# Will this change to a Trainium2 kernel pass its check?

The kernel runs 4 model parts in a row (eva02, gmlpl, whispd, pythia410) on the 8 cores of one Trainium2 chip. It is written with Tile and Bass and kept as a source tree under src/, which a build step joins into one file. The check builds it, runs it in the instruction-level simulator with the race detector on, and compares the outputs with a reference. The source before the change passes.

## The change

~~~diff
--- a/src/eva02/load.py
+++ b/src/eva02/load.py
@@ -25,6 +25,10 @@
     whole("eva02.wo", ins["eva02_w_o"].rearrange("(k p) n -> p k n", p=128))
     for key in ("gate", "up"):
         whole("eva02.w" + key, ins[f"eva02_w_{key}"].rearrange("(p c) n -> p c n", c=CH))
+def later(kit):
+    def whole(name, src):
+        kit.stream.add(name, lambda: [(kit.buf(name)[:], src)])
+    ins = kit.ins
     kit.stream.add("gmlpl.wpos", lambda: [(kit.buf("gmlpl.wpos")[:], ins["gmlpl_w_pos0"].rearrange("(t p) s -> p t s", p=128))])
     src = ins["eva02_w_down"].rearrange("(k p) n -> p k n", p=HP)
     whole("eva02.wslice", src[:, :, bass.ds(kit.pid * 128, 128)])
--- a/src/eva02/plan.py
+++ b/src/eva02/plan.py
@@ -22,8 +22,8 @@
         ("v", (P, KT, P), BF16, "e.qkv", "e.attend"),
         ("wo", (P, CORES, D), BF16, "e.qkv", "e.mix"),
         *((f"w{n}", (P, CH, HT * HP), BF16, "e.qkv", "e.mlp") for n in ("gate", "up")),
-        *((f"wdown#{k}", (HP, 4, D), BF16, "e.qkv", "e.down") for k in range(2 * HT)),
-        ("wslice", (HP, HCH, P), BF16, "e.qkv", "e.mix"),
+        *((f"wdown#{k}", (HP, 4, D), BF16, "e.mix", "e.down") for k in range(2 * HT)),
+        ("wslice", (HP, HCH, P), BF16, "e.mix", "e.mix"),
         ("own12", (2, P), FP32, "e.mix", "e.mlp"),
         ("two12", (2, 2, P), BF16, "e.mix", "e.mlp"),
         ("s1", (OWN, D), FP32, "e.mix", "e.down"),
--- a/src/gmlpl/plan.py
+++ b/src/gmlpl/plan.py
@@ -23,12 +23,12 @@
 def bufs():
     c = LAST["c"]
     one = [
-        ("wu", (P, CH, CHANNELS), BF16, "e.mlp", c),
-        ("wv", (P, CH, CHANNELS), BF16, "e.mlp", c),
+        ("wu", (P, CH, CHANNELS), BF16, "g.in", c),
+        ("wv", (P, CH, CHANNELS), BF16, "g.in", c),
         ("wout", (P, M, D), BF16, "g.in", c),
         ("pick2", (OWN, 2, 96 + 84), BF16, "g.out", c),
         ("pick1", (OWN, 664), BF16, "g.out", c),
-        ("wpos", (P, 4, N), BF16, "e.qkv", "e.mix"),
+        ("wpos", (P, 4, N), BF16, "e.mix", "e.mix"),
         ("wT", (P, len(SOURCES), N), BF16, "e.mix", c),
         ("rs", (33, 2, N), BF16, "g.in", "g.in"),
         ("rsf", (33, N), FP32, "g.in", "g.in"),
--- a/src/pythia410/load.py
+++ b/src/pythia410/load.py
@@ -2,18 +2,19 @@
 def angles(kit):
     tile = kit.buf("pythia410.angle")
     return [(tile[:, i, :], kit.ins["pythia410_" + n][:, :].to_broadcast([B, ROT])) for i, n in enumerate(("cos", "sin"))]
+def cache(kit, n):
+    tile, src = kit.buf(f"pythia410.{n}raw"), kit.ins[f"pythia410_{n}_past"].rearrange("b h s e -> s b h e")
+    return [(tile[:, b : b + 12, 64 * h : 64 * h + 64], src[:, b : b + 12, h, :]) for b in range(0, B, 12) for h in range(2)]
+def keys(kit):
+    kit.stream.add("pythia410.kraw", lambda: cache(kit, "k"))
 def stream(kit):
     add, ins = kit.stream.add, kit.ins
-    def cache(n):
-        tile, src = kit.buf(f"pythia410.{n}raw"), ins[f"pythia410_{n}_past"].rearrange("b h s e -> s b h e")
-        return [(tile[:, b : b + 12, 64 * h : 64 * h + 64], src[:, b : b + 12, h, :]) for b in range(0, B, 12) for h in range(2)]
     def qkv():
         tile = kit.buf("pythia410.wqkv")
         return [(tile[:, :, i, :], ins["pythia410_w_" + n].rearrange("(p c) n -> p c n", c=CH)) for i, n in enumerate("qkv")]
     def whole(name, src):
         add("pythia410." + name, lambda: [(kit.buf("pythia410." + name)[:], src)])
-    add("pythia410.kraw", lambda: cache("k"))
-    add("pythia410.vraw", lambda: cache("v"))
+    add("pythia410.vraw", lambda: cache(kit, "v"))
     add("pythia410.wqkv", qkv)
     whole("wup", ins["pythia410_w_up"].rearrange("(p c) n -> p c n", c=CH))
     whole("wo", ins["pythia410_w_o"][:, :])
--- a/src/pythia410/plan.py
+++ b/src/pythia410/plan.py
@@ -16,10 +16,10 @@
 )
 def bufs():
     one = [
-        ("kraw", (P, B, P), BF16, "w.cross", "p.attend"),
+        ("kraw", (P, B, P), BF16, "e.mlp", "g.out"),
         ("vraw", (P, B, P), BF16, "w.cross", "p.attend"),
-        ("kT", (P, B, PAST + 1), BF16, "w.cross", "p.attend"),
-        ("qd", (P, B, B), BF16, "w.cross", "p.attend"),
+        ("kT", (P, B, PAST + 1), BF16, "e.down", "p.attend"),
+        ("qd", (P, B, B), BF16, "e.down", "p.attend"),
         ("wqkv", (P, CH, 3, P), BF16, "w.cross", "p.attend"),
         ("wo", (P, D), BF16, "w.mlp", "p.out"),
         ("wup", (P, CH, 512), BF16, "w.mlp", "p.out"),
--- a/src/schedule.py
+++ b/src/schedule.py
@@ -68,7 +68,7 @@
     kit.nc.gpsimd.memset(kit.buf("vec.rows")[:], 0.0)
     kit.stream.now(kit.nc.sync, ["vec.rows"], BLOCKS.moves(kit))
     e_load.owned(kit)
-    for load in (e_load.stream, w_load.source, g_load.stream, w_load.stream, p_load.stream):
+    for load in (e_load.stream, w_load.source, e_load.later, p_load.keys, g_load.stream, w_load.stream, p_load.stream):
         load(kit)
 def vectors(kit):
     sp, load = kit.nc.sync, kit.stream.now
@@ -86,37 +86,39 @@
 def eva02(kit, fill, pump, gates):
     kit.ropes = Ring(kit.arena, "eva02.rope", 4)
     enter(kit, "e.qkv")
-    pump("eva02.wup")
+    pump("whispd.wcv")
     vectors(kit)
-    pump("eva02.wdown#3")
     fill.chain(e_qkv.run(kit))
     e_boot.blanks(kit)
     e_plan.COLS.widen(kit)
     fill.add("q", e_qkv.rest_of_q(kit))
     fill.add("turn", w_prep.turn_memory(kit, 6))
     fill.finish("q", "turn")
+    w_prep.send_memory(kit)
     enter(kit, "e.attend")
     BLOCKS.turn(kit, 7)
     fill.chain(e_attend.run(kit))
     enter(kit, "e.mix")
+    fill.add("source", w_prep.source(kit, 6))
+    fill.spend(7.0)
+    fill.chain(e_mix.run(kit, 0, 2, lambda: fill.spend(3.0)), lambda: pump("eva02.wdown#1", gates["e.mix"]))
     g_prep.lower(kit)
-    fill.chain(e_mix.run(kit, 0, 2, lambda: warm.idle(kit, 3.5)))
     fill.chain(e_terms.make(kit, 6))
     fill.chain(g_prep.turn(kit, Banks(kit.arena, 6, 2)))
-    warm.idle(kit, 2.5, 5)
+    warm.idle(kit, 1.5, 5)
     enter(kit, "e.mlp")
-    fill.chain(e_mlp.run(kit, (0, 6)), lambda: pump("gmlpl.wu", gates["e.mlp"]))
-    w_prep.send_memory(kit)
+    fill.chain(e_mlp.run(kit, (0, 6)), lambda: pump("pythia410.kraw", gates["e.mlp"]))
     fill.chain(e_terms.spread(kit, 7))
-    fill.add("source", w_prep.source(kit, 6))
+    fill.add("keys", p_prep.keys(kit, 6))
     enter(kit, "e.down")
     fill.chain(e_down.run(kit, 0, 2))
 def gmlpl(kit, fill, pump, gates):
     gb, gc = g_config.PARTS
     enter(kit, "g.in")
     g_plan.COLS.widen(kit)
+    pump("gmlpl.wout", gates["e.down"])
     fill.chain(g_inproj.gather(kit, Banks(kit.arena, 2, 2), lambda: fill.spend(3.0)))
-    fill.spend(3.5)
+    fill.spend(4.5)
     g_inproj.arrange(kit, gb, "dve")
     fill.chain(g_inproj.side_half(kit, gb, Banks(kit.arena, 0, 2), g_config.SOURCES[:2], 0.0), lambda: pump("whispd.wv", gates["g.in.b"]))
     fill.chain(g_inproj.gate_half(kit, gb, Banks(kit.arena, 2, 2)))
@@ -137,6 +139,7 @@
     fill.add("mask", w_prep.causal(kit, 6))
 def whispd(kit, fill, pump, gates, y0):
     _, gc = g_config.PARTS
+    fill.finish("source", "keys")
     enter(kit, "w.self")
     kit.consts.turned_rows(kit)
     fill.finish("mask")
@@ -144,11 +147,9 @@
     fill.add("gmlp", g_inproj.gate_half(kit, gc, Banks(kit.arena, 6, 2)), g_gate.run(kit, gc, 6, 3.0, False), *others[0], g_out.wait(4.0), *others[1])
     fill.chain(w_self.run(kit))
     pump("whispd.wco2", gates["w.heads.q"])
-    fill.finish("source")
     enter(kit, "w.cross")
     fill.chain(w_cross.run(kit, lambda: kit.wires.gather(y0[:, :, :], kit.buf("eva02.y")[:], "R p f -> S R p f")))
-    pump("pythia410.kraw", gates["w.heads.cq"])
-    fill.add("keys", p_prep.keys(kit, 6))
+    pump("pythia410.vraw", gates["w.heads.cq"])
     results.split_rows(kit, kit.outs[0], y0, [(row, 0, 8, j, n) for row, n, j in e_config.PIECES])
     enter(kit, "w.mlp")
     pump("pythia410.wqkv", gates["w.wco"])
@@ -158,7 +159,7 @@
     for row, at in ((48, 0), (0, 48)):
         kit.nc.sync.dma_start(out=kit.outs[2][row : row + 48, :], in_=y2[at : at + 48, :768])
     p_plan.COLS.widen(kit)
-    fill.finish("gmlp", "keys")
+    fill.finish("gmlp")
 def pythia410(kit, fill, y1):
     enter(kit, "p.attend")
     fill.chain(p_qkv.run(kit))
--- a/src/whispd/plan.py
+++ b/src/whispd/plan.py
@@ -18,14 +18,14 @@
     + [(n, "whispd_" + n, D, as_row) for n in ("b_o", "b_co")],
 )
 def bufs():
-    heads = [("w" + n, (P, CH, TRIO), BF16, "e.mlp" if n in ("ck", "cv") else "g.in", "w.self" if n in ("ck", "cv") else "w.self" if n in "qkv" else "w.cross") for n in ("q", "k", "v", "cq", "ck", "cv")]
+    heads = [("w" + n, (P, CH, TRIO), BF16, "e.qkv" if n in ("ck", "cv") else "g.in", "g.out" if n in ("ck", "cv") else "w.self" if n in "qkv" else "w.cross") for n in ("q", "k", "v", "cq", "ck", "cv")]
     one = heads + [
         ("mem", (96, 2, D), BF16, "boot", "e.attend"),
         ("memT", (P, CH, PART), BF16, "boot", "e.down"),
-        ("wcv2", (P, CH, P), BF16, "e.mlp", "w.self"),
-        ("bcv2", (1, P), BF16, "e.mlp", "w.self"),
-        ("ckT", (P, MEM), BF16, "e.mlp", "w.cross"),
-        ("cv", (P, KT, P), BF16, "e.mlp", "w.cross"),
+        ("wcv2", (P, CH, P), BF16, "e.mix", "w.self"),
+        ("bcv2", (1, P), BF16, "e.mix", "w.self"),
+        ("ckT", (P, MEM), BF16, "e.mix", "w.cross"),
+        ("cv", (P, KT, P), BF16, "e.mix", "w.cross"),
         ("wo", (P, 4, D), BF16, "g.out", "w.cross"),
         ("wo2", (HD, 4, D), BF16, "g.out", "w.cross"),
         ("wco", (P, 4, D), BF16, "w.self", "w.mlp"),
@@ -49,7 +49,7 @@
         ("part", (N, D), BF16, "w.mlp", "w.mlp"),
         ("sum", (N, SLICE), BF16, "w.mlp", "w.mlp"),
     ]
-    one += [("two", (P, 2, CH, PART), BF16, "e.mlp", "w.self")]
+    one += [("two", (P, 2, CH, PART), BF16, "e.mix", "w.self")]
     return [Buf("whispd." + n, *rest) for n, *rest in one] + COLS.plan()
 def landing():
     return [
~~~

## Review

The change moves loads, buffer lifetimes and the order of filler work. This look asks how src/schedule.py orders phases before the change.

~~~text
$ cat -n src/schedule.py | sed -n '1,80p'
1	from contextlib import ExitStack
2	from src.common import arena, consts, exchange, results, warm
3	from src.common.arena import Banks, Ring
4	from src.common.dims import BF16, CORES
5	from src.common.interleave import Fillers
6	from src.common.kit import Kit
7	from src.common.stream import Stream
8	from src.common.vectors import Rows
9	from src.eva02 import attend as e_attend
10	from src.eva02 import boot as e_boot
11	from src.eva02 import config as e_config
12	from src.eva02 import down as e_down
13	from src.eva02 import load as e_load
14	from src.eva02 import mix as e_mix
15	from src.eva02 import mlp as e_mlp
16	from src.eva02 import plan as e_plan
17	from src.eva02 import qkv as e_qkv
18	from src.eva02 import terms as e_terms
19	from src.gmlpl import config as g_config
20	from src.gmlpl import gate as g_gate
21	from src.gmlpl import inproj as g_inproj
22	from src.gmlpl import load as g_load
23	from src.gmlpl import out as g_out
24	from src.gmlpl import plan as g_plan
25	from src.gmlpl import prep as g_prep
26	from src.pythia410 import attend as p_attend
27	from src.pythia410 import load as p_load
28	from src.pythia410 import out as p_out
29	from src.pythia410 import plan as p_plan
30	from src.pythia410 import prep as p_prep
31	from src.pythia410 import qkv as p_qkv
32	from src.vectors import BLOCKS
33	from src.whispd import cross_attn as w_cross
34	from src.whispd import load as w_load
35	from src.whispd import mlp as w_mlp
36	from src.whispd import plan as w_plan
37	from src.whispd import prep as w_prep
38	from src.whispd import self_attn as w_self
39	STAGES = (
40	    "boot", "e.qkv", "e.attend", "e.mix", "e.mlp", "e.down", "g.in", "g.gate", "g.out",
41	    "w.self", "w.cross", "w.mlp", "p.attend", "p.out", "end",
42	)
43	def run(tc, ins, outs):
44	    landing = e_plan.landing() + g_plan.landing() + w_plan.landing() + p_plan.landing()
45	    bufs = consts.plan("boot", "end") + Rows.plan() + BLOCKS.plan() + landing + e_plan.bufs() + g_plan.bufs() + w_plan.bufs() + p_plan.bufs()
46	    with ExitStack() as stack:
47	        plan = stack.enter_context(arena.opened(tc, bufs, STAGES))
48	        small = stack.enter_context(tc.tile_pool(name="small", bufs=6))
49	        kit = Kit(tc, ins, outs, plan, small, pid=tc.nc.partition_id(), fill=Fillers())
50	        kit.stream = Stream(kit)
51	        kit.fill.idle = lambda us: warm.idle(kit, us)
52	        y0 = tc.nc.dram_tensor("y0_all", [CORES, 80, e_config.D], BF16)
53	        y1 = tc.nc.dram_tensor("y1_all", [416, CORES, g_config.SLICE], BF16)
54	        kit.mem = tc.nc.dram_tensor("mem_all", [CORES, 128, 6, 192], BF16)
55	        dsts = [kit.buf(b.name)[:] for b in landing] + [y0[:, :, :], y1[:, :, :], kit.mem[:, :, :, :]]
56	        kit.wires = stack.enter_context(exchange.opened(tc, dsts, 48))
57	        stack.enter_context(tc.manual_schedule())
58	        begin(kit)
59	        layers(kit, y0, y1)
60	def enter(kit, stage):
61	    kit.arena.now = stage
62	def begin(kit):
63	    kit.consts = consts.Consts(kit)
64	    kit.consts.warm(kit)
65	    warm.idle(kit, 4.5)
66	    e_load.first(kit)
67	    w_load.memory(kit)
68	    kit.nc.gpsimd.memset(kit.buf("vec.rows")[:], 0.0)
69	    kit.stream.now(kit.nc.sync, ["vec.rows"], BLOCKS.moves(kit))
70	    e_load.owned(kit)
71	    for load in (e_load.stream, w_load.source, g_load.stream, w_load.stream, p_load.stream):
72	        load(kit)
73	def vectors(kit):
74	    sp, load = kit.nc.sync, kit.stream.now
75	    load(sp, ["rows"], [*e_plan.ROWS.moves(kit), *g_plan.ROWS.moves(kit), *w_plan.HEAD_ROWS.moves(kit), *w_plan.ROWS.moves(kit), *p_plan.ROWS.moves(kit)])
76	    load(sp, ["gmlpl.cols"], g_plan.COLS.moves(kit))
77	    load(sp, ["whispd.cols"], w_plan.COLS.moves(kit))
78	    load(sp, ["pythia410.cols"], p_plan.COLS.moves(kit))
79	    load(sp, ["pythia410.angle"], p_load.angles(kit))
80	def layers(kit, y0, y1):
~~~

The lines show one plan of buffers opened over STAGES and the stage marker set by enter; they left open how a buffer gets its address from its first and last stage. This look asks how the arena assigns addresses, checks stages and reuses bytes between buffers.

~~~text
$ cat -n src/common/arena.py | sed -n '1,80p'
1	from contextlib import contextmanager
2	from dataclasses import dataclass
3	from concourse import bass
4	from src.common.dims import BANK, bytes_of
5	@dataclass(frozen=True)
6	class Buf:
7	    name: str
8	    shape: tuple
9	    dtype: object
10	    first: str
11	    last: str
12	def place(bufs, stages, limit):
13	    at = {s: i for i, s in enumerate(stages)}
14	    items = []
15	    for b in bufs:
16	        lo, hi = at[b.first], at[b.last]
17	        assert lo <= hi, b
18	        items.append((b.name, bytes_of(b.shape, b.dtype), lo, hi))
19	    assert len({n for n, *_ in items}) == len(items), "two buffers of one name"
20	    keys = (
21	        lambda i: (-i[1] * (1 + i[3] - i[2]), i[0]),
22	        lambda i: (-i[1], i[2], i[0]),
23	        lambda i: (i[2], -i[3], -i[1], i[0]),
24	        lambda i: (-(i[3] - i[2]), -i[1], i[0]),
25	    )
26	    worst = []
27	    for key in keys:
28	        order = sorted(items, key=key)
29	        for _ in range(40):
30	            out, top, late = lowest(order)
31	            if top <= limit:
32	                return out
33	            worst.append((top, late))
34	            order.remove(late)
35	            order.insert(0, late)
36	    raise AssertionError(f"SBUF plan: {min(worst)} for {limit}")
37	def lowest(order):
38	    put, out, top, late = [], {}, 0, None
39	    for item in order:
40	        name, size, lo, hi = item
41	        here = 0
42	        for o, e in sorted((o, o + s) for o, s, l, h in put if l <= hi and lo <= h):
43	            if here + size <= o:
44	                break
45	            here = max(here, e)
46	        put.append((here, size, lo, hi))
47	        out[name] = here
48	        if here + size > top:
49	            top, late = here + size, item
50	    return out, top, late
51	class Arena:
52	    def __init__(self, sbuf, psum, bufs, stages, limit):
53	        self.sbuf, self.psum = sbuf, psum
54	        self.bufs = {b.name: b for b in bufs}
55	        self.offsets = place(bufs, stages, limit)
56	        self.tiles = {}
57	        self.count = 0
58	        self.at = {s: i for i, s in enumerate(stages)}
59	        self.now = stages[0]
60	    def get(self, name):
61	        if name not in self.tiles:
62	            self.tiles[name] = self.fresh(name)
63	        self.check(name)
64	        return self.tiles[name]
65	    def check(self, name):
66	        b = self.bufs[name]
67	        assert self.at[b.first] <= self.at[self.now] <= self.at[b.last], f"{name} lives from {b.first} to {b.last}, not in {self.now}"
68	    def fresh(self, name):
69	        b = self.bufs[name]
70	        self.check(name)
71	        self.count += 1
72	        return self.sbuf.tile(list(b.shape), b.dtype, name=f"{name.replace('.', '_')}_{self.count}", offset=self.offsets[name])
73	    def bank(self, bank, shape, dtype, name):
74	        self.count += 1
75	        return self.psum.tile(list(shape), dtype, name=f"ps_{name}_{self.count}", offset=bank * BANK)
76	class Banks:
77	    def __init__(self, arena, first, turns, width=1):
78	        self.arena, self.first, self.turns, self.width, self.n = arena, first, turns, width, 0
79	    def take(self, shape, dtype, name):
80	        b = self.first + (self.n % self.turns) * self.width
~~~

The arena look showed bytes shared by buffers with disjoint stage ranges, and an assertion that each get falls inside the stage range. This look asks what turn_memory, send_memory, source and causal in src/whispd/prep.py read, write, put in banks and wait for.

~~~text
$ cat -n src/whispd/prep.py | sed -n '1,80p'
1	from src.common.arena import Banks
2	from src.common.dims import ALU, BF16, FP32, P
3	from src.common.interleave import Wait, Work
4	from src.common.matmul import chain, copy_out
5	from src.whispd import common
6	from src.whispd.config import CH, HD, MASKED, N, PART
7	from src.whispd.plan import HEAD_ROWS
8	def turn_memory(kit, first_bank):
9	    mem, memT = kit.buf("whispd.mem"), kit.buf("whispd.memT")
10	    banks = Banks(kit.arena, first_bank, 2)
11	    for half in range(2):
12	        ps = banks.take([P, CH, 96], BF16, "memT")
13	        for c in range(CH):
14	            kit.nc.tensor.transpose(ps[:, c, :], mem[:, half, c::CH], kit.consts.ident[:96, :96])
15	        copy_out(kit, "act" if half else "dve", memT[:, :, 96 * half : 96 * half + 96], ps[:])
16	        yield Work(0.9)
17	def send_memory(kit):
18	    kit.wires.gather(kit.mem[:, :, :, :], kit.buf("whispd.memT")[:], "R p c m -> S R p c m")
19	def compact(kit):
20	    for i in range(2):
21	        at, to = common.slot(kit, i), slice(HD * i, HD * i + HD)
22	        kit.nc.gpsimd.tensor_copy(kit.buf("whispd.wcv2")[:, :, to], kit.buf("whispd.wcv")[:, :, at])
23	        kit.nc.gpsimd.tensor_copy(kit.buf("whispd.bcv2")[:, to], kit.vecs["whispd.b_cv"][:, at])
24	def source(kit, first_bank):
25	    banks, parts = Banks(kit.arena, first_bank, 2), []
26	    def fetch(g):
27	        parts.append(kit.arena.fresh("whispd.two"))
28	        kit.nc.sync.dma_start(out=parts[g][:], in_=kit.mem[2 * g : 2 * g + 2].rearrange("r p c m -> p r c m"))
29	    compact(kit)
30	    fetch(0)
31	    for g in range(4):
32	        yield Wait(2.0)
33	        yield from keys(kit, banks, g, parts[g])
34	        yield from values(kit, banks, g, parts[g])
35	        if g < 3:
36	            fetch(g + 1)
37	def keys(kit, banks, g, part):
38	    nc, w, bias = kit.nc, kit.buf("whispd.wck"), kit.vecs["whispd.b_ck"]
39	    ps = banks.take([P, 2 * PART], FP32, "ck")
40	    view, ones = ps[:].rearrange("p (r m) -> p r m", r=2), HEAD_ROWS.ones(kit, 1).to_broadcast([1, 2 * PART])
41	    for c in range(CH + 1):
42	        for i in range(2):
43	            at, rows = common.slot(kit, i), slice(HD * i, HD * i + HD)
44	            if c < CH:
45	                nc.tensor.matmul(view[rows], w[:, c, at], part[:, :, c, :], start=c == 0, stop=False, skip_group_check=True)
46	            else:
47	                nc.tensor.matmul(ps[rows, :], bias[:, at], ones, start=False, stop=True, skip_group_check=True)
48	        if c % 2:
49	            yield Work(0.6)
50	    copy_out(kit, "act" if g % 2 else "dve", kit.buf("whispd.ckT")[:, 2 * PART * g : 2 * PART * (g + 1)], ps[:])
51	def values(kit, banks, g, part):
52	    w, cv, bias = (kit.buf("whispd." + n) for n in ("wcv2", "cv", "bcv2"))
53	    ps = banks.take([P, 3, P], FP32, "cv")
54	    for tile, row, r, m, n in ((0, 0, 0, 0, 128), (1, 0, 0, 128, 64), (1, 64, 1, 0, 64), (2, 0, 1, 64, 128)):
55	        own = [(part[:, r, c, m : m + n], w[:, c, :]) for c in range(CH)]
56	        chain(kit, ps[row : row + n, tile, :], own + [(HEAD_ROWS.ones(kit, n), bias[:])])
57	        yield Work(0.7)
58	    copy_out(kit, "dve" if g % 2 else "act", cv[:, 3 * g : 3 * g + 3, :], ps[:])
59	def causal(kit, bank):
60	    nc, mask = kit.nc, kit.buf("whispd.mask")
61	    nc.gpsimd.memset(mask[:], 0.0)
62	    nc.gpsimd.affine_select(out=mask[:], in_=mask[:], pattern=[[-1, N]], compare_op=ALU.is_ge, fill=MASKED, base=0, channel_multiplier=1)
63	    ps = kit.arena.bank(bank, [N, N], BF16, "maskT")
64	    nc.tensor.transpose(ps[:], mask[:], kit.consts.ident[:N, :N])
65	    nc.vector.tensor_copy(kit.buf("whispd.maskT")[:], ps[:])
66	    yield Work(0.3)
~~~

Hazards now named are stage checks on wck, two and kraw, and banks 6 and 7. This look asks in what order fill runs chains, adds, spend and finish.

~~~text
$ cat -n src/common/interleave.py | sed -n '1,80p'
1	from dataclasses import dataclass, field
2	class Work(float):
3	    pass
4	class Wait(float):
5	    pass
6	@dataclass
7	class Filler:
8	    name: str
9	    steps: object
10	    ready: float = 0.0
11	@dataclass
12	class Fillers:
13	    now: float = 0.0
14	    queue: list = field(default_factory=list)
15	    open: object = None
16	    idle: object = None
17	    def add(self, name, *stages):
18	        self.queue.append(Filler(name, (what for steps in stages for what in steps), self.now))
19	    def step(self):
20	        f = self.open
21	        try:
22	            what = next(f.steps)
23	        except StopIteration:
24	            self.queue.remove(f)
25	            self.open = None
26	            return
27	        if isinstance(what, Wait):
28	            f.ready, self.open = self.now + what, None
29	        else:
30	            self.now += what
31	    def spend(self, us):
32	        end = self.now + us
33	        while self.now < end:
34	            if self.open is None:
35	                self.open = next((f for f in self.queue if f.ready <= self.now), None)
36	            if self.open is None:
37	                until = min([end, *(f.ready for f in self.queue)])
38	                self.idle(until - self.now)
39	                self.now = until
40	                continue
41	            self.step()
42	    def finish(self, *names):
43	        while left := [f for f in self.queue if f.name in names]:
44	            if self.open is None:
45	                self.open = left[0]
46	            self.step()
47	    def chain(self, steps, then=None):
48	        for what in steps:
49	            if isinstance(what, Wait):
50	                self.spend(what)
51	                continue
52	            self.now += what
53	            if then:
54	                then()
55	                then = None
~~~

The changed schedule places the pump of wpos, wslice and two wdown parts beside e_mix. This look asks what e_mix.run does in order, which banks it takes and when it runs its callback.

~~~text
$ cat -n src/eva02/mix.py | sed -n '1,80p'
1	from src.common import norm, warm
2	from src.common.arena import Banks
3	from src.common.dims import CORES, FP32
4	from src.common.interleave import Work
5	from src.common.matmul import chain
6	from src.eva02.config import CH, D, EPS, OWN
7	from src.eva02.plan import ROWS
8	HALVES = (slice(0, 512), slice(512, D))
9	def run(kit, bank, turn_bank, beside):
10	    nc = kit.nc
11	    mixall, wo, xo, x1, n2, h2T = (kit.buf("eva02." + n) for n in ("mixall", "wo", "xo", "x1", "n2", "h2T"))
12	    ps, stats = [kit.arena.bank(bank + i, [OWN, 512], FP32, "wo") for i in range(2)], kit.small.tile([OWN, 2, 6], FP32, name="ln_stats")
13	    for i, at in enumerate(HALVES):
14	        nc.tensor.matmul(ps[i][:], kit.consts.ident[:OWN, :OWN], xo[:, at], start=True, stop=False)
15	        nc.tensor.matmul(ps[i][:], ROWS.ones(kit, OWN), kit.vecs["eva02.b_o"][:, at], start=False, stop=False)
16	    warm.idle(kit, 2.5, bank + 2)
17	    for i, at in enumerate(HALVES):
18	        kit.gate("e.mix", chain(kit, ps[i][:], ((mixall[:, r, :], wo[:, r, at]) for r in range(CORES)), start=False))
19	        yield Work(2.1)
20	    for i, at in enumerate(HALVES):
21	        nc.vector.bn_stats(out=stats[:, i, :], in_=ps[i][:])
22	        nc.scalar.copy(x1[:, at], ps[i][:])
23	    mv = norm.finish_stats(kit, stats[:], OWN, EPS)
24	    norm.apply(kit, n2[:], x1[:], mv, OWN)
25	    beside()
26	    norm.feature_major(kit, Banks(kit.arena, turn_bank, 2), n2[:], OWN, CH, lambda c: h2T[:, c, :], kit.vecs["eva02.g_m"], kit.vecs["eva02.b_m"])
27	    for i in range(2):
28	        kit.wires.gather(kit.buf(f"eva02.h2all{i}")[:], h2T[:, 4 * i : 4 * i + 4, :], "R p c j -> S p R c j")
29	    yield Work(0.6)
~~~

The changed schedule moves g_prep.lower after e_mix and fetches wpos later. This look asks what lower and turn of src/gmlpl/prep.py read and write, on which engines and banks.

~~~text
$ cat -n src/gmlpl/prep.py | sed -n '1,70p'
1	from src.common.arena import Banks
2	from src.common.dims import ALU, BF16, FP32, P
3	from src.common.interleave import Work
4	from src.common.matmul import chain, copy_out
5	from src.gmlpl.config import M, N, SHIFT, SOURCES
6	from src.gmlpl.plan import ROWS
7	def lower(kit):
8	    w = kit.buf("gmlpl.wpos")
9	    for t in range(4):
10	        kit.nc.gpsimd.affine_select(
11	            out=w[:, t, :], in_=w[:, t, :], pattern=[[-1, N]], compare_op=ALU.is_ge, fill=0.0, base=128 * t, channel_multiplier=1
12	        )
13	def first_column(s0):
14	    return 128 * (s0 // 128)
15	def turn(kit, banks):
16	    nc, low, wT = kit.nc, kit.buf("gmlpl.wpos"), kit.buf("gmlpl.wT")
17	    for i, (s0, rows) in enumerate(SOURCES):
18	        ps, c0 = banks.take([P, N], BF16, "wT"), first_column(s0)
19	        for t in range(c0 // 128, 4):
20	            nc.tensor.transpose(ps[:rows, 128 * t : 128 * t + 128], low[:, t, s0 : s0 + rows], kit.consts.ident[:])
21	        copy_out(kit, "dve", wT[:rows, i, c0:], ps[:rows, c0:])
22	        yield Work(0.5)
23	def terms(kit, banks):
24	    nc, wT, rs, rsf, ones = kit.nc, kit.buf("gmlpl.wT"), kit.buf("gmlpl.rs"), kit.buf("gmlpl.rsf"), kit.consts.ones
25	    at = ROWS.row
26	    ps = banks.take([at + 1, N], FP32, "rs")
27	    for i, (s0, rows) in enumerate(SOURCES):
28	        c0 = first_column(s0)
29	        nc.tensor.matmul(ps[at:, c0:], ones[:rows, 0:1], wT[:rows, i, c0:], start=i == 0, stop=True, skip_group_check=True)
30	    yield Work(1.0)
31	    nc.vector.tensor_copy(rs[at:, 0, :], ps[at:])
32	    nc.vector.tensor_tensor(out=rsf[at:], in0=ps[at:], in1=rs[at:, 0, :], op=ALU.subtract)
33	    nc.vector.tensor_copy(rs[at:, 1, :], rsf[at:])
34	    for m in range(M):
35	        ps, b = banks.take([P, N], FP32, "term"), kit.vecs["gmlpl.b_s"][0:1, 128 * m : 128 * m + 128]
36	        chain(kit, ps[:], [(b, rs[at:, 0, :]), (b, rs[at:, 1, :]), (ROWS.ones(kit, P), kit.vecs["gmlpl.b_pos"])])
37	        copy_out(kit, "act", kit.buf("gmlpl.term")[:, m, :], ps[:])
38	        yield Work(0.9)
39	def picks(kit):
40	    nc, two, one = kit.nc, kit.buf("gmlpl.pick2"), kit.buf("gmlpl.pick1")
41	    nc.gpsimd.memset(two[:], 1.0)
42	    nc.gpsimd.memset(one[:], 1.0)
43	    for side, odd in ((0, 1), (1, 0)):
44	        here = two[:, side, :]
45	        nc.gpsimd.affine_select(out=here, in_=here, pattern=[[-2, 180]], compare_op=ALU.is_equal, fill=0.0, base=168 - odd, channel_multiplier=1)
46	        nc.gpsimd.affine_select(out=here, in_=here, pattern=[[0, 180]], compare_op=ALU.is_ge, fill=0.0, base=23, channel_multiplier=-1)
47	    nc.gpsimd.affine_select(out=one[:], in_=one[:], pattern=[[-1, 664]], compare_op=ALU.is_equal, fill=0.0, base=SHIFT - 24, channel_multiplier=1)
48	    nc.gpsimd.affine_select(out=one[:], in_=one[:], pattern=[[0, 664]], compare_op=ALU.is_ge, fill=0.0, base=-24, channel_multiplier=1)
~~~

These lines show spend suspends source between steps: spend(7.0) ends after its first group, and e_mix's spend(3.0) likely stops inside values of the second group with its bank 7 tile half written. This look asks whether e_terms.make yields Wait before gmlpl turn takes banks 6 and 7.

~~~text
$ cat -n src/eva02/terms.py | sed -n '1,60p'
1	from src.common.dims import ALU, FP32, P
2	from src.common.interleave import Work
3	from src.eva02.config import D, HCH, OWN
4	from src.vectors import BLOCKS
5	HALVES = (slice(0, 512), slice(512, D))
6	ROWS = OWN
7	def make(kit, bank):
8	    nc = kit.nc
9	    w = kit.buf("eva02.wslice")
10	    own, two, every = (kit.buf("eva02." + n) for n in ("own12", "two12", "all12"))
11	    at = BLOCKS.at["eva02.g_hid"][0]
12	    gb = kit.buf("vec.cols16")[:112, at : at + 2 * HCH]
13	    ps = kit.arena.bank(bank, [2, P], FP32, "s12")
14	    for k in range(HCH):
15	        nc.tensor.matmul(ps[:], gb[:, k::HCH], w[:, k, :], start=k == 0, stop=k == HCH - 1)
16	    nc.vector.tensor_copy(two[:, 0, :], ps[:])
17	    nc.vector.tensor_tensor(out=own[:], in0=ps[:], in1=two[:, 0, :], op=ALU.subtract)
18	    nc.vector.tensor_copy(two[:, 1, :], own[:])
19	    kit.wires.gather(every[:], two[:], "R p i f -> S p i R f")
20	    yield Work(2.0)
21	def spread(kit, spread_bank):
22	    every = kit.buf("eva02.all12")
23	    sums = [every[:, i].rearrange("p r f -> p (r f)") for i in range(2)]
24	    for i, out in enumerate((kit.buf("eva02.s1"), kit.buf("eva02.s2"))):
25	        pick = kit.consts.ident[0:2, i : i + 1].to_broadcast([2, ROWS])
26	        for at in HALVES:
27	            ps = kit.arena.bank(spread_bank, [ROWS, 512], FP32, "spread")
28	            kit.nc.tensor.matmul(ps[:], pick, sums[0][:, at], start=True, stop=False)
29	            kit.nc.tensor.matmul(ps[:], pick, sums[1][:, at], start=False, stop=i == 0)
30	            if i == 1:
31	                kit.nc.tensor.matmul(ps[:], kit.consts.ones[0:1, :ROWS], kit.vecs["eva02.b_down"][0:1, at], start=False, stop=True)
32	            kit.nc.scalar.copy(out[:, at], ps[:])
33	            yield Work(0.7)
~~~

e_terms.make yields Work 2.0 alone and takes bank 6, so no spend lies there, and turn takes banks 6 and 7 over SOURCES. The source filler's timing rests on CH in src/whispd/config.py, which has not been read. This look asks for the whispd sizes.

~~~text
$ grep -rnE = src/whispd/config.py
1:N, D, HEADS, HD = 96, 768, 12, 64
2:MEM = 1536
3:EPS = 1e-5
4:CH = 6
5:PART = MEM // 8
6:KT = MEM // 128
7:TRIO = 3 * HD
8:HID = 384
9:HT = 3
10:SLICE = D // 8
11:MASKED = -1e30
~~~

CH is 6, so source spends 4.6 a group. The library side of placed tiles is still open. This look asks what docs/ say of tiles placed by offset, of use of an old tile after a new one is placed over it, and of deadlock.

~~~text
$ grep -rnE 'offset|deadlock|overlap|alias|older tile|stale|released' docs
(library or docs, not printed)
~~~

The docs grep pointed to docs/SKILL.md line 167 for placed tiles and printed it cut short. This look asks what it says of a tile placed by offset, its release and later access.

~~~text
$ grep -rnE 'pool\.tile\(.*offset|released by|tile release|offset=|reads? (an )?(old|earlier|released) tile|invalidat|Deadlock' docs/SKILL.md
(library or docs, not printed)
~~~

SKILL.md line 169 pointed to the Tile page under programming-models for waits and deadlock at compile. This look asks which page of docs/ describes placed tiles and a cycle found at compile.

~~~text
$ grep -rnE 'Deadlock detected|tile\(.*offset=|last access of the|releases? (a|the|its) tile|placed tile' docs/trainium-docs/programming-models
(library or docs, not printed)
~~~

The page docs/trainium-docs/programming-models/02-tile.md covers offsets at lines 48 to 64 and a deadlock of written order at line 206. This look asks what happens to an older placed tile whose later instructions come after a new tile's first write.

~~~text
$ cat -n docs/trainium-docs/programming-models/02-tile.md | sed -n '46,66p'
(library or docs, not printed)
~~~

Lines 46 to 66 of the page showed that a placed tile's first write waits for the last use of the tile written earlier on those bytes; line 206 was the order on one engine. The SBUF plan's fit and the DRAM read of mem_all stay open. The question is whether the half written bank 7 tile stops the build.

## Verdict

1. The change adds filler source (banks 6 and 7, prep.py line 25) in e.mix with spend(7.0), then spend(3.0) inside e_mix.run. Before, source was added after e_mix, g_prep.turn and e_terms.spread.
2. By interleave.py lines 31 to 41, the first group costs Wait 2.0, keys 3 × 0.6 and values 4 × 0.7: 6.6. The 7.0 thus finishes it and reaches the next Wait, ready at 8.6.
3. mix.py line 19 adds 2 × 2.1, so the clock is at 11.2. spend(3.0) runs keys (1.8) and two steps of values (1.4): 3.2. It stops with the second group's cv tile in bank 7 half written.
4. e_terms.make takes bank 6, whose keys tile is finished. g_prep.turn takes banks 6 and 7 alternately over SOURCES, so its second tile lies on the open cv tile. make and turn hold no Wait.
5. 02-tile.md line 48: the new tile's first write waits for the older tile's last use. That use follows later: values' matmuls on nc.tensor and its copy. turn's transposes stand ahead on nc.tensor under manual_schedule (schedule.py line 57), so the waits form a cycle (line 206).
6. Stage asserts: source and keys finish before w.self; closed for wck, wcv and kraw. Gate e.mix is set before its pump; closed. Gate e.down, the SBUF fit and mem_all's read order remain open and weigh less than step 5.

Forecast: deadlock.

## The check

~~~text
tile_stack_eva02_gmlpl_whispd_pythia410.py: 50 modules, 1959 lines
E   concourse.bass_interp.DeadlockException: Deadlock detected!
E   Tile ps_wT_203_1242 (needed by I-1243, InstMatmult from src/gmlpl/prep.py:20) is waiting for a slot of tag 'offset=14336 bytes=2048 bufs=1 align_bytes=32' of pool 'banks' (bufs=1); all of that tag's slots are held by ps_cv_195_1162.
E   If the tiles on a line above must be live at the same time, raise bufs= for their tag or give some of them another tag.
E   If tiles on the same bytes must be live at the same time, give one of them other bytes, for example with offset= or a larger ring window.
Core 0 deadlocked waiting for tile slot ps_wT_203_1242 (space=PSUM, bytes=262144, tag=Some("offset=14336 bytes=2048 bufs=1 align_bytes=32_banks_98")) in I-1243
(cores stuck: [0]; every core's waits and its program are in check.log)
1 failed
~~~

## Finding the cause

The output names ps_wT_203 of prep.py line 20 waiting for the slot held by ps_cv_195 in bank 7. This look asks how much filler time gather and side_half of src/gmlpl/inproj.py offer before gmlpl's terms takes banks 6 and 7 again.

~~~text
$ cat -n src/gmlpl/inproj.py | sed -n '1,75p'
1	from src.common import norm
2	from src.common.dims import ACT, FP32, P
3	from src.common.interleave import Wait, Work
4	from src.common.matmul import chain, copy_out
5	from src.gmlpl.config import CH, CHANNELS, D, EPS, M, OWN, PARTS
6	from src.gmlpl.plan import ROWS
7	def gather(kit, turn_banks, beside):
8	    src, n, hT = kit.buf("eva02.y")[:64, :D], kit.buf("gmlpl.n"), kit.buf("gmlpl.hT")
9	    for part in PARTS:
10	        kit.nc.gpsimd.memset(kit.buf(f"gmlpl.stats.{part.name}")[:], 0.0)
11	    mv = norm.row_stats(kit, src, OWN, D, EPS)
12	    norm.apply(kit, n[:], src, mv, OWN)
13	    beside()
14	    norm.feature_major(kit, turn_banks, n[:], OWN, CH, lambda c: hT[:, c, :], kit.vecs["gmlpl.g_a"], kit.vecs["gmlpl.b_a"])
15	    kit.wires.gather(kit.buf("gmlpl.land")[:], hT[:].rearrange("p c j -> p (c j)"), "R p f -> S p R f")
16	    yield Work(0.5)
17	def arrange(kit, part, engine):
18	    land = kit.buf("gmlpl.land")[:].rearrange("p r (c j) -> p c r j", c=CH)[:, :, :, part.row : part.row + part.own]
19	    for c in range(0, CH, 3):
20	        copy_out(kit, engine, kit.buf(f"gmlpl.hall.{part.name}")[:, c : c + 3], land[:, c : c + 3])
21	def side_half(kit, part, banks, sources, arrival):
22	    nc, x = kit.nc, part.name
23	    hall, vg, stats, wv = *(kit.buf(f"gmlpl.{n}.{x}") for n in ("hall", "vg", "stats")), kit.buf("gmlpl.wv")
24	    flat = hall[:].rearrange("p c r j -> p c (r j)")
25	    yield Wait(arrival)
26	    for i, (s0, rows) in enumerate(sources):
27	        ps, at = banks.take([rows, CHANNELS], FP32, "v"), s0 - part.t0
28	        first = chain(kit, ps[:], [(ROWS.ones(kit, rows), kit.vecs["gmlpl.b_v"])] + [(flat[:, c, at : at + rows], wv[:, c, :]) for c in range(CH)])
29	        kit.gate(f"g.in.{x}", first)
30	        nc.scalar.activation(vg[:rows, i, :], ps[:], ACT.Gelu_apprx_tanh)
31	        nc.vector.bn_stats(out=stats[:rows, i, :], in_=vg[:rows, i, :])
32	        yield Work(1.9)
33	    kit.wires.gather(kit.buf(f"gmlpl.statall.{x}")[:], stats[:].rearrange("p i k -> p (i k)"), "R p f -> S p R f")
34	def gate_half(kit, part, banks):
35	    nc, x, n = kit.nc, part.name, part.n
36	    hall, wu, ug = kit.buf(f"gmlpl.hall.{x}"), kit.buf("gmlpl.wu"), kit.buf(f"gmlpl.ug.{x}")
37	    for m in range(M):
38	        ps = banks.take([P, n], FP32, "u")
39	        chain(kit, ps[:], ((wu[:, c, 128 * m : 128 * m + 128], hall[:, c].rearrange("p r j -> p (r j)")) for c in range(CH)))
40	        nc.scalar.activation(ug[:, m, :], ps[:], ACT.Gelu_apprx_tanh, bias=kit.vecs["gmlpl.b_u"][:, m : m + 1])
41	        yield Work(CH * n / 1400)
~~~

The output does not show the second filler, keys, which the change puts into the queue behind source. This look asks which banks and how many steps p_prep.keys has, and whether it leaves a tile open between steps.

~~~text
$ cat -n src/pythia410/prep.py | sed -n '1,40p'
1	from src.common.arena import Banks
2	from src.common.dims import BF16, P
3	from src.common.interleave import Work
4	from src.common.matmul import copy_out
5	from src.pythia410.config import B, PAST
6	def keys(kit, first_bank):
7	    kit.nc.gpsimd.memset(kit.buf("pythia410.qd")[:], 0.0)
8	    raw, kT = kit.buf("pythia410.kraw"), kit.buf("pythia410.kT")
9	    banks = Banks(kit.arena, first_bank, 2)
10	    for b in range(0, B, 8):
11	        ps = banks.take([P, 8, P], BF16, "kT")
12	        for i in range(8):
13	            kit.nc.tensor.transpose(ps[:, i, :], raw[:, b + i, :], kit.consts.ident[:])
14	        copy_out(kit, "act" if b % 16 else "dve", kT[:, b : b + 8, 0:PAST], ps[:])
15	        yield Work(0.9)
~~~

Filler time also passes in gate.py, whose lines 10 and 19 yield Wait. This look asks how much Wait g_gate.run has and which banks it takes while source or keys may be open.

~~~text
$ cat -n src/gmlpl/gate.py | sed -n '1,60p'
1	from src.common import norm
2	from src.common.dims import ALU, FP32, P
3	from src.common.interleave import Wait, Work
4	from src.gmlpl.config import EPS, M, SOURCES
5	def run(kit, part, bank, wait, together):
6	    nc, x, n = kit.nc, part.name, part.n
7	    vg, ug, side, gated = (kit.buf(f"gmlpl.{a}.{x}") for a in ("vg", "ug", "side", "gated"))
8	    wT, term, every = kit.buf("gmlpl.wT"), kit.buf("gmlpl.term"), kit.buf(f"gmlpl.statall.{x}")
9	    mine = SOURCES[part.source : part.source + part.tiles]
10	    yield Wait(wait)
11	    mv = kit.small.tile([128, 3, 2], FP32, name="side_mv")
12	    for i, (_, rows) in enumerate(mine):
13	        nc.vector.bn_aggr(out=mv[:rows, i, :], in_=every[:rows, :, 6 * i : 6 * i + 6])
14	    for rows in sorted({r for _, r in mine}):
15	        ks = [i for i, (_, r) in enumerate(mine) if r == rows]
16	        norm.rsqrt(kit, mv[:rows, ks[0] : ks[-1] + 1, 1], EPS, rows)
17	    for i, (_, rows) in enumerate(mine):
18	        norm.apply(kit, kit.buf(f"gmlpl.vn.{part.source + i}")[:rows, :], vg[:rows, i, :], mv[:rows, i, :], rows)
19	    yield Wait(2.0)
20	    sums = [(i, *s) for i, s in enumerate(SOURCES[: part.source + part.tiles])]
21	    ps = {}
22	    def add(m, i, s0, rows):
23	        t0 = max(s0, part.t0)
24	        if i == 0:
25	            ps[m] = kit.arena.bank(bank + m % (M if together else 2), [P, n], FP32, "side")
26	        out = ps[m][:, t0 - part.t0 :] if i >= part.source and part.t0 else ps[m][:]
27	        cols = slice(t0 if i >= part.source and part.t0 else part.t0, part.t0 + n)
28	        lhsT = kit.buf(f"gmlpl.vn.{i}")[:rows, 128 * m : 128 * m + 128]
29	        ins = nc.tensor.matmul(out, lhsT, wT[:rows, i, cols], start=i == 0, stop=True, skip_group_check=True)
30	        kit.gate(f"g.gate.{x}", ins)
31	    def gate(m):
32	        at = slice(part.t0, part.t0 + n)
33	        nc.vector.scalar_tensor_tensor(out=side[:], in0=ps[m][:], scalar=kit.vecs["gmlpl.g_s"][:, m : m + 1], in1=term[:, m, at], op0=ALU.mult, op1=ALU.add)
34	        nc.vector.tensor_tensor(out=gated[:, m, :], in0=side[:], in1=ug[:, m, :], op=ALU.mult)
35	    if together:
36	        for one in sums:
37	            for m in range(M):
38	                add(m, *one)
39	        for m in range(M):
40	            gate(m)
41	    else:
42	        for m in range(M):
43	            for one in sums:
44	                add(m, *one)
45	            gate(m)
46	            yield Work(len(sums) * n / 1950)
47	    yield Work(1.0)
~~~

Line 32 of src/gmlpl/out.py yields Wait, and the diff's context shows g_out.wait(4.0) inside the filler gmlp. This look asks which steps and banks send, add and wait have.

~~~text
$ cat -n src/gmlpl/out.py | sed -n '1,60p'
1	from concourse import bass
2	from src.common import reduce
3	from src.common.dims import FP32
4	from src.common.interleave import Wait, Work
5	from src.common.matmul import chain, copy_out
6	from src.gmlpl.config import D, M, SHIFT, SLICE
7	from src.gmlpl.plan import ROWS
8	COLS = (slice(0, 512), slice(512, D))
9	def owners_rows(kit, out):
10	    if out.step == 2:
11	        return kit.buf("gmlpl.pick2")[:, 1 - out.first, bass.ds(84 - kit.pid * 12, 96)]
12	    return kit.buf("gmlpl.pick1")[:, bass.ds(SHIFT + out.first - kit.pid * 40, out.rows)]
13	def send(kit, out, bank):
14	    nc, part = kit.nc, out.part
15	    gated, w, part_sum = kit.buf(f"gmlpl.gated.{part.name}"), kit.buf("gmlpl.wout"), kit.buf(f"gmlpl.part.{out.name}")
16	    x = kit.buf("eva02.y")[:64, :D]
17	    cols = slice(out.first, out.first + out.step * (out.rows - 1) + 1, out.step)
18	    for i, at in enumerate(COLS):
19	        ps = kit.arena.bank(bank + i, [out.rows, at.stop - at.start], FP32, "gout")
20	        chain(kit, ps[:], [(owners_rows(kit, out), x[:, at]), *((gated[:, m, cols], w[:, m, at]) for m in range(M))])
21	        copy_out(kit, "dve" if i else "act", part_sum[:, at], ps[:])
22	        yield Work(0.9)
23	    reduce.send_slices(kit, kit.buf(f"gmlpl.partall.{out.name}")[:], part_sum[:], SLICE)
24	def add(kit, out, bank):
25	    ps = kit.arena.bank(bank, [out.rows, SLICE], FP32, "gsum")
26	    ident, ones = kit.consts.ident[: out.rows, : out.rows], ROWS.ones(kit, out.rows)
27	    first = reduce.add_up(kit, ps[:], kit.buf(f"gmlpl.partall.{out.name}"), ident, [kit.vecs["gmlpl.b_out"]], ones)
28	    kit.gate(f"g.out.{out.name}", first)
29	    copy_out(kit, "act", kit.buf(f"gmlpl.sum.{out.name}")[:], ps[:])
30	    yield Work(0.7)
31	def wait(us):
32	    yield Wait(us)
~~~

This look asks for the present fill, warm and pump lines of src/schedule.py in the changed kernel.

~~~text
$ grep -rnE 'fill\.|warm\.|enter\(|pump\(' src/schedule.py
51:        kit.fill.idle = lambda us: warm.idle(kit, us)
60:def enter(kit, stage):
65:    warm.idle(kit, 4.5)
88:    enter(kit, "e.qkv")
89:    pump("whispd.wcv")
91:    fill.chain(e_qkv.run(kit))
94:    fill.add("q", e_qkv.rest_of_q(kit))
95:    fill.add("turn", w_prep.turn_memory(kit, 6))
96:    fill.finish("q", "turn")
98:    enter(kit, "e.attend")
100:    fill.chain(e_attend.run(kit))
101:    enter(kit, "e.mix")
102:    fill.add("source", w_prep.source(kit, 6))
103:    fill.spend(7.0)
104:    fill.chain(e_mix.run(kit, 0, 2, lambda: fill.spend(3.0)), lambda: pump("eva02.wdown#1", gates["e.mix"]))
106:    fill.chain(e_terms.make(kit, 6))
107:    fill.chain(g_prep.turn(kit, Banks(kit.arena, 6, 2)))
108:    warm.idle(kit, 1.5, 5)
109:    enter(kit, "e.mlp")
110:    fill.chain(e_mlp.run(kit, (0, 6)), lambda: pump("pythia410.kraw", gates["e.mlp"]))
111:    fill.chain(e_terms.spread(kit, 7))
112:    fill.add("keys", p_prep.keys(kit, 6))
113:    enter(kit, "e.down")
114:    fill.chain(e_down.run(kit, 0, 2))
117:    enter(kit, "g.in")
119:    pump("gmlpl.wout", gates["e.down"])
120:    fill.chain(g_inproj.gather(kit, Banks(kit.arena, 2, 2), lambda: fill.spend(3.0)))
121:    fill.spend(4.5)
123:    fill.chain(g_inproj.side_half(kit, gb, Banks(kit.arena, 0, 2), g_config.SOURCES[:2], 0.0), lambda: pump("whispd.wv", gates["g.in.b"]))
124:    fill.chain(g_inproj.gate_half(kit, gb, Banks(kit.arena, 2, 2)))
125:    fill.chain(g_prep.terms(kit, Banks(kit.arena, 6, 2)))
126:    enter(kit, "g.gate")
128:    fill.chain(g_gate.run(kit, gb, 0, 0.0, True))
129:    enter(kit, "g.out")
132:    pump("whispd.wo2", gates["g.gate.b"])
133:    fill.add("side", g_inproj.side_half(kit, gc, Banks(kit.arena, 6, 2), g_config.SOURCES[2:], 0.0))
134:    fill.chain(g_out.send(kit, g_config.ODD, 0))
135:    fill.spend(2.7)
136:    fill.chain(g_out.add(kit, g_config.ODD, 2))
138:    fill.finish("side")
(60 lines in all)
~~~

With source at a Wait when e_mix ends, g.in's 3.0 and 4.5 would finish its third group and then open keys, whose steps end with their copy; the count of keys' steps rests on B. This look asks for B and M.

~~~text
$ grep -rnE '^[A-Z, ]*\b(B|M|PAST)\b[A-Z, ]* = ' src
src/gmlpl/config.py:5:M = 3
src/pythia410/config.py:1:B, D, HD = 48, 1024, 64
src/pythia410/config.py:2:PAST = 128
~~~

This look asks whether any generator of src/eva02 yields Wait, which would let source go on before g.in.

~~~text
$ grep -rnE 'Wait|spend|gate\(' src/eva02
src/eva02/down.py:16:        kit.gate("e.down", chain(kit, gram[:], ((raw[:, r, :OWN], raw[:, r, :]) for r in range(CORES)), start=t == 0, stop=last))
src/eva02/mix.py:18:        kit.gate("e.mix", chain(kit, ps[i][:], ((mixall[:, r, :], wo[:, r, at]) for r in range(CORES)), start=False))
src/eva02/mlp.py:19:                    kit.gate("e.mlp", chain(kit, out, pairs, start=half == 0, stop=half == 1))
~~~

The lines of gather, gate.run and g_out show when fillers run in gmlpl, and the whispd stages follow after finish. This look asks which banks the code of src/common takes beside warm.py, since norm and reduce run between filler steps.

~~~text
$ grep -rnE 'bank|Wait' src/common
src/common/norm.py:47:def feature_major(kit, banks, n, rows, chunks, out, gain, bias):
src/common/norm.py:50:        ps = banks.take([128, half, rows], BF16, "turned")
src/common/warm.py:3:def idle(kit, us, bank=7):
src/common/warm.py:6:        ps = kit.arena.bank(bank, [128, 512], FP32, "warm")
src/common/interleave.py:4:class Wait(float):
src/common/interleave.py:27:        if isinstance(what, Wait):
src/common/interleave.py:49:            if isinstance(what, Wait):
src/common/arena.py:73:    def bank(self, bank, shape, dtype, name):
src/common/arena.py:75:        return self.psum.tile(list(shape), dtype, name=f"ps_{name}_{self.count}", offset=bank * BANK)
src/common/arena.py:82:        return self.arena.bank(b, shape, dtype, name)
src/common/arena.py:95:    with tc.tile_pool(name="arena", bufs=1) as sbuf, tc.tile_pool(name="banks", bufs=1, space=bass.MemoryType.PSUM) as psum:
src/common/vectors.py:64:    def turn(self, kit, bank):
src/common/vectors.py:65:        ps = kit.arena.bank(bank, [128, self.n], BF16, "vec")
~~~

The greps gave B = 48, thus six steps of keys, and no Wait or spend in src/eva02, so fillers next run in g.in after e_mix. The first run got as far as a wait for a bank, so the arena's plan had been placed within its limit; no line shows what the races do. The question for this run is whether a source stopped at its Wait lets the build and the run finish.

The message names ps_wT_203 (prep.py line 20) waiting for bank 7, offset 14336, held by ps_cv_195, the tile of whispd's values. The change starts source in e.mix. spend(7.0) finishes its first group (2.0 + 1.8 + 2.8 = 6.6). The beside spend(3.0) of schedule.py line 104 then runs 1.8 of keys and 1.4 of values and stops with two of four row steps of the second group's cv tile still unwritten. g_prep.turn then takes bank 7 at its second tile, but the cv tile's remaining matmuls and copy come later in written order, behind turn's transposes. A group needs more than 4.6, because the copy out follows the last step of 0.7.

~~~diff
--- a/src/schedule.py
+++ b/src/schedule.py
@@ -101,7 +101,7 @@
     enter(kit, "e.mix")
     fill.add("source", w_prep.source(kit, 6))
     fill.spend(7.0)
-    fill.chain(e_mix.run(kit, 0, 2, lambda: fill.spend(3.0)), lambda: pump("eva02.wdown#1", gates["e.mix"]))
+    fill.chain(e_mix.run(kit, 0, 2, lambda: fill.spend(5.0)), lambda: pump("eva02.wdown#1", gates["e.mix"]))
     g_prep.lower(kit)
     fill.chain(e_terms.make(kit, 6))
     fill.chain(g_prep.turn(kit, Banks(kit.arena, 6, 2)))
~~~

The second group of source ends at 4.6 of 5.0 with its copy out, so turn and spread find banks 6 and 7 free. In g.in the third group ends and keys, whose steps close their tile, stands open before terms. The check likely passes.

~~~text
tile_stack_eva02_gmlpl_whispd_pythia410.py: 50 modules, 1959 lines
Relative error of output 0 in the simulator: 4.868e-03
Relative error of output 1 in the simulator: 6.221e-03
Relative error of output 2 in the simulator: 7.761e-03
Relative error of output 3 in the simulator: 8.249e-03
1 passed
~~~

## Why

The build stops with "Deadlock detected!": ps_wT_203, needed at src/gmlpl/prep.py line 20, waits for the bank 7 slot (offset 14336) held by ps_cv_195. By the printed step sizes, spend(7.0) in src/schedule.py finishes source's first group at 6.6, and the spend(3.0) beside e_mix halts the second after 1.8 of keys and 1.4 of values. Two row steps and the copy of its cv tile then come after g_prep.turn's transposes in written order. Raising that 3.0 to 5.0, more than the 4.6 of a group, was the one edit, and the check passed. In these runs the order failed where g_prep.turn took bank 7 over source's unfinished cv tile, and held where source had no unfinished tile whenever g_prep.turn or g_prep.terms took banks 6 and 7.

Read before the verdict: src/schedule.py:1-80, src/common/arena.py:1-80, src/whispd/prep.py:1-80, src/common/interleave.py:1-80, src/eva02/mix.py:1-80, src/gmlpl/prep.py:1-70, src/eva02/terms.py:1-60, docs/trainium-docs/programming-models/02-tile.md:46-66.
